# Will this change to a Trainium2 kernel pass its check?

The kernel runs 3 model parts in a row (mamba780, stable3, mt5d) on the 8 cores of one Trainium2 chip. It is written with Tile and Bass and kept as a source tree under src/, which a build step joins into one file. The check builds it, runs it in the instruction-level simulator with the race detector on, and compares the outputs with a reference. The source before the change passes.

## The change

~~~diff
--- a/src/common/consts.py
+++ b/src/common/consts.py
@@ -2,6 +2,7 @@
 from src.common.types import ALU, BF, F32, P
 EPS = (1e-5, 1e-6)
 class Consts:
+    LN_EXP = "natural_log_exp_and_others"
     def __init__(self, core):
         nc, keep = core.nc, core.arena.region("keep")
         self.keep = keep
--- a/src/common/exchange.py
+++ b/src/common/exchange.py
@@ -1,16 +1,16 @@
 from src.common.types import CORES
 GROUP = [list(range(CORES))]
 class Gather:
-    def __init__(self, core, *pairs, patterns=None):
+    def __init__(self, core, *pairs, stream=None):
         self.pairs = pairs
         outs = [dst for dst, _, _ in pairs]
-        with core.tc.collective(replica_groups=GROUP, shared_outs=outs, sems=len(pairs)) as cc:
+        with core.tc.collective(replica_groups=GROUP, shared_outs=outs, sems=len(pairs), stream=stream) as cc:
             incs = [
                 cc.remote_dma_broadcast_einops(dst, src, remote_sem=sem, repeat=pattern or "R p f -> S p R f")
                 for (dst, src, pattern), sem in zip(pairs, cc.sems)
             ]
             for (dst, _, _), sem, inc in zip(pairs, cc.sems, incs):
                 cc.wait_inc(sem, inc, acquire=[dst])
-def gather(core, dst, src, pattern=None):
-    Gather(core, (dst, src, pattern))
+def gather(core, dst, src, pattern=None, stream=None):
+    Gather(core, (dst, src, pattern), stream=stream)
 
--- a/src/common/stream.py
+++ b/src/common/stream.py
@@ -1,5 +1,5 @@
 from concourse import bass
-LONGEST = 2048
+LONGEST = 1536
 def rows_by_partition(src, blocks):
     return src.rearrange("(p j) c -> p j c", j=blocks)
 def rows_by_block(src, width):
--- a/src/main.py
+++ b/src/main.py
@@ -29,7 +29,7 @@
 def tile_stack_mamba780_stable3_mt5d_kernel(tc, ins, outs):
     nc = tc.nc
     with tc.sbuf_pool(name="arena", bufs=1) as sbuf, tc.psum_pool(name="banks", bufs=1) as psum:
-        core = Core(tc, ins, outs, Arena(sbuf, psum), pid=nc.partition_id())
+        core = Core(tc, ins, outs, Arena(sbuf, psum))
         core.consts = Consts(core)
         with tc.manual_schedule():
             schedule.run(core)
--- a/src/mamba780/layer.py
+++ b/src/mamba780/layer.py
@@ -3,6 +3,7 @@
 from src.mamba780 import conv, decay, inproj, mix, outproj
 def front(core, w):
     nc = core.nc
+    nc.scalar.preload_act_table_set(core.consts.LN_EXP)
     xg = inproj.transposed_input(core, w)
     r, spread = inproj.row_scale(core, w)
     dt, step = decay.time_steps(core, w, xg, r)
@@ -21,5 +22,7 @@
     nc.scalar.activation(gate[:], gate[:], ACT.Silu)
     link = mix.masked_link(core, w, u2)
     values = mix.weighted_values(core, w, u2, dt)
-    return mix.mix(core, w, u2, fade, link, values, gate, cols)
+    send = mix.mix(core, w, u2, fade, link, values, gate, cols)
+    nc.scalar.preload_act_table_set(core.consts.LN_EXP)
+    return send
 
--- a/src/mamba780/outproj.py
+++ b/src/mamba780/outproj.py
@@ -21,6 +21,6 @@
     nc.vector.scalar_tensor_tensor(y[:], ps[:], r[:], w.x_cols[:], op0=ALU.mult, op1=ALU.add)
     y0 = core.consts.keep.tile([P, CORES, c.COLS], BF, name="y0")
     gather(core, y0[:], y[:])
-    nc.scalar.dma_start(out=core.outs[0][:, :], in_=y0[:].rearrange("p r f -> p (r f)"))
+    nc.gpsimd.dma_start(out=core.outs[0][:, :], in_=y0[:].rearrange("p r f -> p (r f)"))
     return y0
 
--- a/src/mamba780/plan.py
+++ b/src/mamba780/plan.py
@@ -9,6 +9,12 @@
         self.acts = acts
         self.x = acts.tile([P, c.D], BF, name="m_x")
         stream.load(core, self.x[:], ins["mamba780_x"][:, :])
+        w_u = ins["mamba780_w_u"]
+        self.w_u = mw.tile([P, c.KD, c.VAL], BF, name="m_wu")
+        self.w_pg = mw.tile([P, c.KD, c.PG], BF, name="m_wpg")
+        self.w_z = mw.tile([P, c.KD, c.VAL], BF, name="m_wz")
+        stream.load(core, self.w_pg[:], stream.rows_by_partition(w_u[:, c.INNER : c.INNER + c.PG], c.KD))
+        core.pid = nc.partition_id()
         self.g_a = acts.tile([P, c.KD], BF, name="m_ga")
         stream.small(core, self.g_a[:], ins["mamba780_g_a"].rearrange("(p j) -> p j", j=c.KD))
         self.w_dt = mw.tile([P, c.KD, c.HEADS], BF, name="m_wdt")
@@ -28,12 +34,7 @@
         stream.small(core, self.rows[c.UB * c.TAPS :, :], ins["mamba780_g_o"].rearrange("(m p) -> m p", p=P))
         self.x_cols = acts.tile([P, c.COLS], BF, name="m_xcols")
         stream.small(core, self.x_cols[:], stream.columns(ins["mamba780_x"], core, 0, c.COLS, c.COLS), "gpsimd")
-        self.w_u = mw.tile([P, c.KD, c.VAL], BF, name="m_wu")
-        self.w_pg = mw.tile([P, c.KD, c.PG], BF, name="m_wpg")
-        self.w_z = mw.tile([P, c.KD, c.VAL], BF, name="m_wz")
-        w_u = ins["mamba780_w_u"]
         stream.load(core, self.w_u[:], stream.rows_by_partition(stream.columns(w_u, core, 0, c.VAL, c.VAL), c.KD))
-        stream.load(core, self.w_pg[:], stream.rows_by_partition(w_u[:, c.INNER : c.INNER + c.PG], c.KD))
         stream.load(core, self.w_z[:], stream.rows_by_partition(ins["mamba780_w_z"][:, :], c.KD))
         self.w_o = mw.tile([P, CORES * c.VB, c.COLS], BF, name="m_wo")
         stream.load(core, self.w_o[:], stream.rows_by_block(ins["mamba780_w_o"][:, :], P))
--- a/src/mt5d/layer.py
+++ b/src/mt5d/layer.py
@@ -1,10 +1,7 @@
 from src.common.exchange import Gather
 from src.common.types import BF, CORES, F32, P
-from src.mt5d import attention, mlp, norm, output, selfattn
+from src.mt5d import attention, mlp, norm, output
 from src.mt5d import config as c
-def self_half(core, w, x2, mask, q):
-    h, x = norm.first(core, w, x2)
-    return selfattn.run(core, w, h, x, mask, q)
 def cross_half(core, w, x, keys, values, q):
     h = norm.columns(core, w, x, 1, 1, "t_hc")
     attention.place_queries(core, q, attention.project_queries(core, h, w.w["cq"], 0, "t_cq"))
--- a/src/mt5d/memory.py
+++ b/src/mt5d/memory.py
@@ -23,6 +23,6 @@
     t = w.mem_side.tile
     every_k = t([P, CORES, c.KD * c.MINE_MEM], BF, name="t_ck")
     every_v = t([c.MINE_MEM, CORES, c.D], BF, name="t_cv")
-    Gather(core, (every_k[:], keys[:].rearrange("p m n -> p (m n)"), None), (every_v[:], values[:], None))
+    Gather(core, (every_k[:], keys[:].rearrange("p m n -> p (m n)"), None), (every_v[:], values[:], None), stream="side")
     return every_k, every_v
 
--- a/src/mt5d/selfattn.py
+++ b/src/mt5d/selfattn.py
@@ -25,9 +25,8 @@
     every = t([c.T, 3, CORES, c.COLS], BF, name="t_qkv")
     gather(core, every[:], own[:], "R p n f -> S p n R f")
     return every[:].rearrange("p n r f -> p n (r f)")
-def run(core, w, h, x, mask, q):
+def run(core, w, rows, x, mask, q):
     nc, t = core.nc, w.acts.tile
-    rows = project(core, w, h)
     banks = [core.arena.bank(5 + i, [P, c.KD, c.T], BF, name=f"t_qktps{i}") for i in range(2)]
     for i in range(2):
         for m in range(c.KD):
--- a/src/schedule.py
+++ b/src/schedule.py
@@ -4,48 +4,61 @@
 from src.mt5d import attention as mt5_attention
 from src.mt5d import layer as mt5
 from src.mt5d import memory as mt5_memory
+from src.mt5d import norm as mt5_norm
 from src.mt5d import plan as mt5_plan
 from src.mt5d import selfattn as mt5_self
 from src.stable3 import keys as stable_keys
 from src.stable3 import norm, oproj, qkv, scores, softmax, tables, values
 from src.stable3 import plan as stable_plan
+CHUNK = 5
 def run(core):
     m = mamba_plan.Weights(core)
     s = stable_plan.Weights(core)
     kt = stable_keys.Transposer(core)
     send = mamba.front(core, m)
     every = mamba_out.exchange(core, m, send)
-    kt.pump(6)
     tab = tables.Tables(core, s)
     y0 = mamba_out.project_out(core, m, every)
-    kt.pump(8)
+    kt.pump(CHUNK)
     cached = stable_plan.Values(core)
     x = oproj.doubled(core, s, y0)
     xn = norm.normalized(core, s, y0)
-    kt.pump(3)
     h = norm.transposed(core, s, xn)
     turned = qkv.queries(core, s, tab, h)
     spread = scores.spread_queries(core, s, tab, turned)
+    kt.pump(CHUNK)
     k = qkv.turn_rows(core, s, qkv.project(core, s, h, "k", 5))
     v = qkv.project(core, s, h, "v", 6)
+    out = stable_plan.Output(core)
     own = qkv.own_scores(core, s, turned, k)
-    out = stable_plan.Output(core)
-    kt.pump(stable_keys.UNITS)
-    sc = scores.cache_scores(core, s, kt, spread)
+    sc = scores.CacheScores(core, s, kt, spread)
+    sc.chunk()
+    sc.chunk()
+    for _ in range(4):
+        kt.pump(CHUNK)
+        sc.chunk()
     t = mt5_plan.Weights(core)
+    p, new = softmax.weights(core, s, sc.out, own)
     t.load_qkv()
-    p, new = softmax.weights(core, s, sc, own)
-    mixed = values.mix(core, s, tab, cached, p, new, v)
+    mix = values.Mix(core, s, tab, p, new, v)
+    for i in range(values.CHUNKS):
+        mix.chunk(i, cached)
+        if i:
+            mix.fold(i - 1)
+    mix.fold(values.CHUNKS - 1)
     t.load_memory()
-    x2 = oproj.run(core, s, out, mixed, x)
     for n in ("o", "cq", "co"):
         t.load_square(n)
     t.load_mlp()
+    x2 = oproj.near(core, s, out, mix.out, x)
     mask = mt5_self.causal(core, t)
     q_self, q_cross = (mt5_attention.blank_queries(core, t, n) for n in ("t_qself", "t_qcross"))
+    h, x0 = mt5_norm.first(core, t, x2)
+    rows = mt5_self.project(core, t, h)
+    oproj.far(core, s, out, x, x2)
     keys, vals = mt5_memory.project(core, t)
     keys, vals = mt5_memory.exchange(core, t, keys, vals)
-    xs = mt5.self_half(core, t, x2, mask, q_self)
+    xs = mt5_self.run(core, t, rows, x0, mask, q_self)
     xc = mt5.cross_half(core, t, xs, keys, vals, q_cross)
     mt5.mlp_half(core, t, xc)
 
--- a/src/stable3/oproj.py
+++ b/src/stable3/oproj.py
@@ -6,9 +6,9 @@
 def doubled(core, w, y0):
     flat = y0[:].rearrange("p r f -> p (r f)")
     width = flat.shape[1]
-    x = w.small.tile([c.B, c.D], BF, name="s_x")
-    core.nc.scalar.dma_start(out=x[:, :width], in_=flat[c.FIRST :, :])
-    core.nc.scalar.dma_start(out=x[:, width:], in_=flat[c.FIRST :, : c.D - width])
+    x = core.consts.keep.tile([c.B, c.D], BF, name="s_x")
+    core.nc.gpsimd.dma_start(out=x[:, :width], in_=flat[c.FIRST :, :])
+    core.nc.gpsimd.dma_start(out=x[:, width:], in_=flat[c.FIRST :, : c.D - width])
     return x
 def project(core, w, every, weight, x, first, width, bank, name):
     ps = core.arena.bank(bank, [c.B, width], name=f"s_{name}ps")
@@ -17,16 +17,17 @@
     y = w.late.tile([c.B, width], BF, name=f"s_y{name}")
     core.nc.vector.tensor_tensor(y[:], ps[:], x[:, bass.ds(core.pid * width + first, width)], op=ALU.add)
     return y
-def run(core, w, out, mixed, x):
-    every = w.late.tile([c.E, CORES, c.HEADS * c.B], BF, name="s_every")
+def near(core, w, out, mixed, x):
+    every = w.every = w.late.tile([c.E, CORES, c.HEADS * c.B], BF, name="s_every")
     gather(core, every[:], mixed[:].rearrange("e n b -> e (n b)"))
-    near = project(core, w, every, out.near, x, 0, c.NEAR, 5, "near")
+    own = project(core, w, every, out.near, x, 0, c.NEAR, 5, "near")
     x2 = core.consts.keep.tile([c.B, CORES, c.NEAR], BF, name="x2")
-    gather(core, x2[:], near[:])
-    far = project(core, w, every, out.far, x, c.X2, c.FAR, 6, "far")
+    gather(core, x2[:], own[:])
+    return x2
+def far(core, w, out, x, x2):
+    own = project(core, w, w.every, out.far, x, c.X2, c.FAR, 6, "far")
     rest = w.late.tile([c.B, CORES, c.FAR], BF, name="s_rest")
-    gather(core, rest[:], far[:])
-    core.nc.scalar.dma_start(out=core.outs[1][:, : c.X2], in_=x2[:].rearrange("p r f -> p (r f)"))
-    core.nc.scalar.dma_start(out=core.outs[1][:, c.X2 :], in_=rest[:].rearrange("p r f -> p (r f)"))
-    return x2
+    gather(core, rest[:], own[:], stream="side")
+    core.nc.sync.dma_start(out=core.outs[1][:, : c.X2], in_=x2[:].rearrange("p r f -> p (r f)"))
+    core.nc.sync.dma_start(out=core.outs[1][:, c.X2 :], in_=rest[:].rearrange("p r f -> p (r f)"))
 
--- a/src/stable3/scores.py
+++ b/src/stable3/scores.py
@@ -1,7 +1,8 @@
 from src.common.matmul import BankGroup
-from src.common.types import ACT, ALU, BF, P
+from src.common.types import ACT, ALU, BF, F32, P
 from src.stable3 import config as c
 PAIRS_A_BANK = 16
+PAIRS_A_CHUNK = 8
 def spread_queries(core, w, tables, turned):
     nc = core.nc
     out = w.small.tile([P, len(c.PARTS), c.PAIRS, c.HEADS], BF, name="s_qspread")
@@ -16,24 +17,33 @@
             else:
                 nc.vector.tensor_scalar(out[:, part, :, :], src, mask, None, op0=ALU.mult)
     return out
-def cache_scores(core, w, kt, queries):
-    nc = core.nc
-    out = w.small.tile([P, c.B * c.SLO], name="s_s", dtype=core.consts.ident32[:].dtype)
-    ps = core.arena.bank(5, [P, c.PAIRS, c.COMBOS, c.HEADS], name="s_sps")
-    for bank in range(c.PAIRS // PAIRS_A_BANK):
-        add = BankGroup(nc, PAIRS_A_BANK * c.BLOCKS)
-        for pair in range(bank * PAIRS_A_BANK, (bank + 1) * PAIRS_A_BANK):
+class CacheScores:
+    def __init__(self, core, w, kt, queries):
+        self.core, self.kt, self.queries = core, kt, queries
+        self.out = w.small.tile([P, c.B * c.SLO], F32, name="s_s")
+        self.chunks = 0
+    def chunk(self):
+        pairs = range(self.chunks * PAIRS_A_CHUNK, (self.chunks + 1) * PAIRS_A_CHUNK)
+        bank = pairs[0] // PAIRS_A_BANK
+        if pairs[0] % PAIRS_A_BANK == 0:
+            self.ps = self.core.arena.bank(5 + bank, [P, PAIRS_A_BANK, c.COMBOS, c.HEADS], name=f"s_sps{bank}")
+            self.add = BankGroup(self.core.nc, PAIRS_A_BANK * c.BLOCKS)
+        for pair in pairs:
             for k in range(c.BLOCKS):
                 combos = c.combos(k)
-                add(
-                    ps[:, pair, combos[0] : combos[-1] + 1, :],
-                    kt.block(pair, k),
-                    queries[:, c.FIRST_PART[k] : c.FIRST_PART[k + 1], pair, :],
+                self.add(
+                    self.ps[:, pair % PAIRS_A_BANK, combos[0] : combos[-1] + 1, :],
+                    self.kt.block(pair, k),
+                    self.queries[:, c.FIRST_PART[k] : c.FIRST_PART[k + 1], pair, :],
                 )
-    flat = ps[:].rearrange("p a c n -> p (a c) n")
-    for n in range(c.HEADS):
-        rows = slice(n * c.SHI, (n + 1) * c.SHI)
-        engine = nc.vector.tensor_copy if n % 2 else nc.scalar.copy
-        engine(out[rows, :], flat[rows, :, n])
-    return out
+        self.chunks += 1
+        if pairs[-1] % PAIRS_A_BANK == PAIRS_A_BANK - 1:
+            self._own_heads(bank)
+    def _own_heads(self, bank):
+        nc = self.core.nc
+        flat = self.ps[:].rearrange("p a c n -> p (a c) n")
+        cols = slice(bank * PAIRS_A_BANK * c.COMBOS, (bank + 1) * PAIRS_A_BANK * c.COMBOS)
+        for n in range(c.HEADS):
+            rows = slice(n * c.SHI, (n + 1) * c.SHI)
+            (nc.vector.tensor_copy if n % 2 else nc.scalar.copy)(self.out[rows, cols], flat[rows, :, n])
 
--- a/src/stable3/values.py
+++ b/src/stable3/values.py
@@ -1,45 +1,54 @@
 from src.common.matmul import BankGroup
 from src.common.types import ALU, BF, F32, P
 from src.stable3 import config as c
-PAIRS_A_BANK = 8
-def mix(core, w, tables, values, p, new, v):
-    nc, t, parts = core.nc, w.late.tile, len(c.PARTS)
-    diag = t([c.B, c.HEADS, c.B], BF, name="s_pdiag")
-    for n in range(c.HEADS):
-        nc.vector.tensor_scalar(diag[:, n, :], core.consts.ident[: c.B, : c.B], new[:, n : n + 1], None, op0=ALU.mult)
-    total = core.arena.bank(1, [c.E, c.B, c.HEADS], name="s_lps")
-    add = BankGroup(nc, c.SLO + c.HEADS)
-    by_slo = p[:].rearrange("p (b s) n -> p s b n", s=c.SLO)
-    for s in range(c.SLO):
-        add(total[:], core.consts.ones[:, : c.E], by_slo[:, s, :, :])
-    for n in range(c.HEADS):
-        add(total[:, :, n], core.consts.ones[: c.B, : c.E], diag[:, n, :])
-    folded = core.arena.over("s_qspread", [P, c.PAIRS, parts, c.HEADS], BF, name="s_pv")
-    by_pair = p[:].rearrange("p (a c) n -> p a c n", c=c.COMBOS)
-    for group in range(c.PAIRS // PAIRS_A_BANK):
-        ps = core.arena.bank(2 + group % 3, [P, PAIRS_A_BANK, parts, c.HEADS], name=f"s_pvps{group}")
-        add = BankGroup(nc, PAIRS_A_BANK * c.BLOCKS)
-        pairs = range(group * PAIRS_A_BANK, (group + 1) * PAIRS_A_BANK)
-        for i, pair in enumerate(pairs):
+PAIRS_A_CHUNK = 8
+CHUNKS = c.PAIRS // PAIRS_A_CHUNK
+class Mix:
+    def __init__(self, core, w, tables, p, new, v):
+        nc, t, parts = core.nc, w.late.tile, len(c.PARTS)
+        self.core, self.tables, self.w = core, tables, w
+        self.by_pair = p[:].rearrange("p (a c) n -> p a c n", c=c.COMBOS)
+        diag = t([c.B, c.HEADS, c.B], BF, name="s_pdiag")
+        for n in range(c.HEADS):
+            nc.vector.tensor_scalar(diag[:, n, :], core.consts.ident[: c.B, : c.B], new[:, n : n + 1], None, op0=ALU.mult)
+        total = core.arena.bank(1, [c.E, c.B, c.HEADS], name="s_lps")
+        add = BankGroup(nc, c.SLO + c.HEADS)
+        by_slo = p[:].rearrange("p (b s) n -> p s b n", s=c.SLO)
+        for s in range(c.SLO):
+            add(total[:], core.consts.ones[:, : c.E], by_slo[:, s, :, :])
+        for n in range(c.HEADS):
+            add(total[:, :, n], core.consts.ones[: c.B, : c.E], diag[:, n, :])
+        self.inverse = t([c.E, c.B, c.HEADS], F32, name="s_linv")
+        nc.vector.reciprocal(self.inverse[:], total[:])
+        self.folded = core.arena.over("s_qspread", [P, c.PAIRS, parts, c.HEADS], BF, name="s_pv")
+        self.sums = core.arena.bank(0, [c.E, c.PAIRS, 2, c.HEADS], name="s_ops")
+        self.add = BankGroup(nc, c.HEADS + CHUNKS * parts)
+        by_b = self.sums[:].rearrange("e a b n -> e (a b) n")
+        for n in range(c.HEADS):
+            self.add(by_b[:, :, n], v[:, n, :], diag[:, n, :])
+        self.out = t([c.E, c.HEADS, c.B], BF, name="s_mix")
+    def chunk(self, i, values):
+        core, nc, parts = self.core, self.core.nc, len(c.PARTS)
+        ps = core.arena.bank(2 + i % 3, [P, PAIRS_A_CHUNK, parts, c.HEADS], name=f"s_pvps{i}")
+        add = BankGroup(nc, PAIRS_A_CHUNK * c.BLOCKS)
+        first = i * PAIRS_A_CHUNK
+        pairs = slice(first, first + PAIRS_A_CHUNK)
+        for j in range(PAIRS_A_CHUNK):
             for k in range(c.BLOCKS):
                 combos = c.combos(k)
                 add(
-                    ps[:, i, c.FIRST_PART[k] : c.FIRST_PART[k + 1], :],
-                    values.block(pair, k),
-                    by_pair[:, pair, combos[0] : combos[-1] + 1, :],
+                    ps[:, j, c.FIRST_PART[k] : c.FIRST_PART[k + 1], :],
+                    values.block(first + j, k),
+                    self.by_pair[:, first + j, combos[0] : combos[-1] + 1, :],
                 )
-        mask = tables.holds[:].unsqueeze(1).unsqueeze(3).to_broadcast([P, PAIRS_A_BANK, parts, c.HEADS])
-        nc.vector.tensor_tensor(folded[:, pairs[0] : pairs[-1] + 1, :, :], ps[:], mask, op=ALU.mult)
-    sums = core.arena.bank(0, [c.E, c.PAIRS, 2, c.HEADS], name="s_ops")
-    add = BankGroup(nc, parts + c.HEADS)
-    for part, (k, combo) in enumerate(c.PARTS):
-        add(sums[:, :, combo // c.SLO, :], tables.fold[:, k, :], folded[:, :, part, :])
-    by_b = sums[:].rearrange("e a b n -> e (a b) n")
-    for n in range(c.HEADS):
-        add(by_b[:, :, n], v[:, n, :], diag[:, n, :])
-    inverse = t([c.E, c.B, c.HEADS], F32, name="s_linv")
-    nc.vector.reciprocal(inverse[:], total[:])
-    out = t([c.E, c.HEADS, c.B], BF, name="s_mix")
-    nc.vector.tensor_tensor(out[:].rearrange("e n b -> e b n"), by_b, inverse[:], op=ALU.mult)
-    return out
+        mask = self.tables.holds[:].unsqueeze(1).unsqueeze(3).to_broadcast([P, PAIRS_A_CHUNK, parts, c.HEADS])
+        nc.vector.tensor_tensor(self.folded[:, pairs, :, :], ps[:], mask, op=ALU.mult)
+    def fold(self, i):
+        nc, first = self.core.nc, i * PAIRS_A_CHUNK
+        pairs, bs = slice(first, first + PAIRS_A_CHUNK), slice(2 * first, 2 * (first + PAIRS_A_CHUNK))
+        for part, (k, combo) in enumerate(c.PARTS):
+            self.add(self.sums[:, pairs, combo // c.SLO, :], self.tables.fold[:, k, :], self.folded[:, pairs, part, :])
+        by_b = self.sums[:].rearrange("e a b n -> e (a b) n")
+        dst = self.out[:].rearrange("e n b -> e b n")[:, bs, :]
+        nc.vector.tensor_tensor(dst, by_b[:, bs, :], self.inverse[:, bs, :], op=ALU.mult)
 
~~~

## Review

Nothing has been read yet. The change touches tiles, the use of PSUM banks, collective streams and DMA queues, and adds two activation table preloads. Which files make up src/, so that each touched piece can be opened?

~~~text
$ wc -l src/*
    1 src/NAME
  206 src/build.py
   47 src/common/arena.py
   25 src/common/consts.py
   14 src/common/core.py
   15 src/common/exchange.py
    9 src/common/matmul.py
   15 src/common/norms.py
   15 src/common/softmax.py
   12 src/common/stream.py
    9 src/common/transpose.py
   10 src/common/types.py
   35 src/main.py
   14 src/mamba780/config.py
   22 src/mamba780/conv.py
   34 src/mamba780/decay.py
   42 src/mamba780/inproj.py
   24 src/mamba780/layer.py
   50 src/mamba780/mix.py
   25 src/mamba780/outproj.py
   39 src/mamba780/plan.py
   66 src/mt5d/attention.py
   17 src/mt5d/config.py
   28 src/mt5d/layer.py
   27 src/mt5d/memory.py
   27 src/mt5d/mlp.py
   40 src/mt5d/norm.py
   21 src/mt5d/output.py
   35 src/mt5d/plan.py
   39 src/mt5d/selfattn.py
   50 src/schedule.py
   24 src/stable3/config.py
   28 src/stable3/keys.py
   17 src/stable3/layer.py
   38 src/stable3/norm.py
   31 src/stable3/oproj.py
   67 src/stable3/plan.py
   42 src/stable3/qkv.py
   38 src/stable3/scores.py
   31 src/stable3/softmax.py
   44 src/stable3/tables.py
   44 src/stable3/values.py
 1417 total
~~~

The list shows 42 files; src/common/arena.py (47 lines) is likely where memory is placed. How does the arena place tiles, regions and banks, and what does over() do with a named tile that another tile still uses?

~~~text
$ cat -n src/common/arena.py | sed -n '1,47p'
1	from src.common.types import BF, BYTES, F32
2	BANK = 2048
3	SBUF_PLAN = {
4	    "kt": (0, 71_680),
5	    "vc": (71_680, 51_200),
6	    "vlast": (61_440, 10_240),
7	    "l1": (71_680, 51_200),
8	    "wqkv": (122_880, 38_400),
9	    "so": (122_880, 20_480),
10	    "l2b": (143_360, 17_920),
11	    "mw": (161_280, 33_952),
12	    "l2": (161_280, 33_952),
13	    "keep": (195_232, 17_248),
14	    "tw": (0, 61_440),
15	    "tm": (71_680, 51_200),
16	    "l3": (161_280, 33_952),
17	}
18	def size_of(shape, dtype):
19	    need = BYTES[dtype]
20	    for n in shape[1:]:
21	        need *= n
22	    return -(-need // 32) * 32
23	class Region:
24	    def __init__(self, arena, name):
25	        self.arena, self.name = arena, name
26	        self.at, self.size = SBUF_PLAN[name]
27	        self.end = self.at + self.size
28	    def tile(self, shape, dtype=BF, name=None):
29	        need = size_of(shape, dtype)
30	        assert self.at + need <= self.end, f"region {self.name} is full at {name}: {need} > {self.end - self.at}"
31	        offset, self.at = self.at, self.at + need
32	        return self.arena.place(offset, shape, dtype, name)
33	class Arena:
34	    def __init__(self, sbuf, psum):
35	        self.sbuf, self.psum = sbuf, psum
36	        self.places = {}
37	    def region(self, name):
38	        return Region(self, name)
39	    def place(self, offset, shape, dtype, name):
40	        self.places[name] = (offset, size_of(shape, dtype))
41	        return self.sbuf.tile(list(shape), dtype, offset=offset, name=name)
42	    def over(self, old, shape, dtype=BF, name=None):
43	        at, size = self.places[old]
44	        assert size_of(shape, dtype) <= size, f"{name} does not fit over {old}"
45	        return self.place(at, shape, dtype, name)
46	    def bank(self, first, shape, dtype=F32, name=None):
47	        return self.psum.tile(list(shape), dtype, offset=first * BANK, name=name)
~~~

This look goes with the arena one. How does src/stable3/plan.py place the regions for weights, cached values and the output, and which queue loads each of them?

~~~text
$ cat -n src/stable3/plan.py | sed -n '1,67p'
1	from src.common import stream
2	from src.common.types import BF, P
3	from src.stable3 import config as c
4	CHUNK = 16
5	class Weights:
6	    def __init__(self, core):
7	        ins, nc = core.ins, core.nc
8	        region = core.arena.region("wqkv")
9	        small = self.small = core.arena.region("l2")
10	        self.late = core.arena.region("l2b")
11	        self.w = {}
12	        for n in ("q", "k", "v"):
13	            w = self.w[n] = region.tile([P, c.KD, c.COLS], BF, name="s_w" + n)
14	            for first, blocks in c.GROUPS:
15	                rows = ins["stable3_w_" + n][first * P : (first + blocks) * P, :]
16	                stream.load(core, w[:, first : first + blocks, :], stream.rows_by_partition(rows, blocks))
17	        self.gains = small.tile([P, 2, c.KD], BF, name="s_gains")
18	        for i, n in enumerate(("g_a", "b_a")):
19	            for first, blocks in c.GROUPS:
20	                src = ins["stable3_" + n][first * P : (first + blocks) * P].rearrange("(p j) -> p j", j=blocks)
21	                stream.small(core, self.gains[:, i, first : first + blocks], src, "gpsimd")
22	        self.turn = small.tile([c.E, 3], BF, name="s_turn")
23	        nc.gpsimd.memset(self.turn[:, 0:1], 1.0)
24	        nc.gpsimd.memset(self.turn[:, 1:], 0.0)
25	        cos, sin = (ins["stable3_" + n].rearrange("o e -> e o") for n in ("cos", "sin"))
26	        h = c.HALF
27	        for rows, col, src in ((0, 0, cos), (h, 0, cos), (h, 1, sin), (0, 2, sin)):
28	            stream.small(core, self.turn[rows : rows + h, col : col + 1], src, "gpsimd")
29	        self.angles = small.tile([c.B, 2, c.HALF], BF, name="s_angles")
30	        for i, n in enumerate(("cos", "sin")):
31	            stream.small(core, self.angles[:, i, :], ins["stable3_" + n][0, :].partition_broadcast(c.B), "gpsimd")
32	def cache_view(cache, first, count):
33	    return cache[first : first + count].rearrange("b h (p s) e -> (h p) b (s e)", s=c.SLO)
34	SLOT = CHUNK * c.SLO * c.E * 2
35	class Keys:
36	    def __init__(self, core):
37	        self.core, self.at = core, core.arena.region("kt").at
38	        self.raw = []
39	        for i in range(c.B // CHUNK):
40	            t = core.arena.place(self.at + (i + 1) * SLOT, [P, CHUNK, c.SLO * c.E], BF, f"s_kin{i}")
41	            stream.load(core, t[:], cache_view(core.ins["stable3_k_past"], i * CHUNK, CHUNK))
42	            self.raw.append(t)
43	    def transposed_chunk(self, i):
44	        return self.core.arena.place(self.at + i * SLOT, [P, CHUNK // 2 * c.BLOCKS, P], BF, f"s_kt{i}")
45	class Values:
46	    def __init__(self, core):
47	        region = core.arena.region("vc")
48	        self.chunks = []
49	        for i in range(c.B // CHUNK):
50	            if i == c.B // CHUNK - 1:
51	                region = core.arena.region("vlast")
52	            t = region.tile([P, CHUNK, c.SLO * c.E], BF, name=f"s_v{i}")
53	            stream.load(core, t[:], cache_view(core.ins["stable3_v_past"], i * CHUNK, CHUNK))
54	            self.chunks.append(t)
55	    def block(self, pair, k):
56	        first = pair * 2 % CHUNK
57	        t = self.chunks[pair * 2 // CHUNK]
58	        return t[:, first : first + 2, :].rearrange("p b f -> p (b f)")[:, k * P : (k + 1) * P]
59	class Output:
60	    def __init__(self, core):
61	        region = core.arena.region("so")
62	        w_o = core.ins["stable3_w_o"]
63	        self.near = region.tile([c.E, c.D // c.E, c.NEAR], BF, name="s_wnear")
64	        self.far = region.tile([c.E, c.D // c.E, c.FAR], BF, name="s_wfar")
65	        for t, first, width in ((self.near, 0, c.NEAR), (self.far, c.X2, c.FAR)):
66	            src = stream.columns(w_o, core, first, width, width).rearrange("(h e) c -> e h c", e=c.E)
67	            stream.load(core, t[:], src)
~~~

The arena tracks no lifetimes: place() and bank() request a tile at a fixed byte offset, place() also records that offset and the size by name, and vlast (61440 to 71680) lies within kt (0 to 71680). How does the transposer consume raw key chunks per unit, and when does it place transposed chunks?

~~~text
$ cat -n src/stable3/keys.py | sed -n '1,28p'
1	from src.common.transpose import transpose
2	from src.common.types import BF, P
3	from src.stable3 import config as c
4	from src.stable3 import plan
5	PER_BANK = 8
6	CHUNK_BLOCKS = plan.CHUNK // 2 * c.BLOCKS
7	UNITS = c.PAIRS * c.BLOCKS // PER_BANK
8	class Transposer:
9	    def __init__(self, core):
10	        self.core, self.keys = core, plan.Keys(core)
11	        self.done, self.chunks = 0, []
12	    def block(self, pair, k):
13	        i = pair * c.BLOCKS + k
14	        return self.chunks[i // CHUNK_BLOCKS][:, i % CHUNK_BLOCKS, :]
15	    def pump(self, units):
16	        nc = self.core.nc
17	        for _ in range(min(units, UNITS - self.done)):
18	            first = self.done * PER_BANK
19	            chunk, at = divmod(first, CHUNK_BLOCKS)
20	            if at == 0:
21	                self.chunks.append(self.keys.transposed_chunk(chunk))
22	            flat = self.keys.raw[chunk][:].rearrange("p b f -> p (b f)")
23	            ps = self.core.arena.bank(self.done % 2, [P, PER_BANK, P], BF, name=f"s_ktps{self.done}")
24	            for j in range(PER_BANK):
25	                transpose(self.core, ps[:, j, :], flat[:, (at + j) * P : (at + j + 1) * P])
26	            dst = self.chunks[chunk][:, at : at + PER_BANK, :]
27	            (nc.scalar.copy if self.done % 5 in (1, 3) else nc.vector.tensor_copy)(dst, ps[:])
28	            self.done += 1
~~~

The plan showed raw chunk i at slot i+1 and s_kt chunk i at slot i. What are B, SLO, E, BLOCKS, PAIRS and PARTS, so that slot offsets and matmul counts can be worked out?

~~~text
$ cat -n src/stable3/config.py | sed -n '1,24p'
1	from src.common.types import CORES, P
2	B = 96
3	FIRST = P - B
4	D = 2560
5	HEADS = 32 // CORES
6	E = 80
7	COLS = HEADS * E
8	GROUPS = ((0, 8), (8, 4), (12, 8))
9	KD = 20
10	HALF = 10
11	SLO = 4
12	SHI = 32
13	PAIRS = B // 2
14	BLOCKS = 5
15	COMBOS = 8
16	SCALE = 0.111803399
17	EPS = 1e-6
18	NEAR = 96
19	FAR = 224
20	X2 = CORES * NEAR
21	def combos(k):
22	    return range(P * k // E, (P * k + P - 1) // E + 1)
23	PARTS = [(k, combo) for k in range(BLOCKS) for combo in combos(k)]
24	FIRST_PART = [sum(len(combos(j)) for j in range(k)) for k in range(BLOCKS + 1)]
~~~

240 blocks make 30 units of 8, five to a 40-block chunk; SLOT is 16*4*80*2 = 10240 bytes, so s_v5 at 61440 lies exactly on s_kin5, read by units 25 to 29. Nothing read yet shows the accumulation flags. How does BankGroup set start and stop, given that values.Mix reads the sums bank before the group ends?

~~~text
$ cat -n src/common/matmul.py | sed -n '1,9p'
1	class BankGroup:
2	    def __init__(self, nc, total):
3	        self.nc, self.total, self.done = nc, total, 0
4	    def __call__(self, out, lhsT, rhs):
5	        first, self.done = self.done == 0, self.done + 1
6	        return self.nc.tensor.matmul(out, lhsT=lhsT, rhs=rhs, start=first, stop=self.done == self.total, skip_group_check=True)
7	def chain(nc, out, pairs):
8	    for i, (lhsT, rhs) in enumerate(pairs):
9	        nc.tensor.matmul(out, lhsT=lhsT, rhs=rhs, start=i == 0, stop=i == len(pairs) - 1)
~~~

The last results did not show how Tile orders a tile placed over another. Which docs lines speak of manual_schedule, offsets, releases or deadlock?

~~~text
$ grep -rnE 'manual_schedule|offset=|deadlock|stream=|in program order|released' docs
(library or docs, not printed)
~~~

The grep pointed to docs/trainium-docs/programming-models/02-tile.md lines 48 to 65 for offsets and 184 for the manual schedule. How far do the waits of an overlapping tile reach, especially users of the earlier tile that come later in the kernel?

~~~text
$ cat -n docs/trainium-docs/programming-models/02-tile.md | sed -n '46,68p'
(library or docs, not printed)
~~~

That grep also pointed to lines 184 and 194 of 02-tile.md, which the offset section does not cover. What does a manual schedule guarantee, and what does it say of cycles?

~~~text
$ cat -n docs/trainium-docs/programming-models/02-tile.md | sed -n '180,225p'
(library or docs, not printed)
~~~

02-tile.md says that, for tiles placed with offset=, the first write to a tile is held until every tile that was written before it on the same bytes has been used for the last time, and that inside a manual_schedule region without engines= each engine issues its instructions in written order. s_gains is the first l2 tile, at 161280, where mw also starts. Which mamba tile is first in mw, before and after?

~~~text
$ cat -n src/mamba780/plan.py | sed -n '1,39p'
1	from concourse import bass
2	from src.common import stream
3	from src.common.types import BF, CORES, F32, P
4	from src.mamba780 import config as c
5	class Weights:
6	    def __init__(self, core):
7	        ins, nc = core.ins, core.nc
8	        mw, acts = core.arena.region("mw"), core.arena.region("l1")
9	        self.acts = acts
10	        self.x = acts.tile([P, c.D], BF, name="m_x")
11	        stream.load(core, self.x[:], ins["mamba780_x"][:, :])
12	        self.g_a = acts.tile([P, c.KD], BF, name="m_ga")
13	        stream.small(core, self.g_a[:], ins["mamba780_g_a"].rearrange("(p j) -> p j", j=c.KD))
14	        self.w_dt = mw.tile([P, c.KD, c.HEADS], BF, name="m_wdt")
15	        stream.load(core, self.w_dt[:], stream.rows_by_partition(ins["mamba780_w_dt"][:, :], c.KD))
16	        self.per_head = acts.tile([P, 3, c.HEADS], BF, name="m_heads")
17	        for i, name in enumerate(("dt_bias", "a_log", "skip")):
18	            stream.small(core, self.per_head[:, i, :], ins["mamba780_" + name][:].partition_broadcast(P))
19	        self.rows = acts.tile([c.UB * c.TAPS + c.VB, P], BF, name="m_rows")
20	        taps = ins["mamba780_taps"]
21	        for m in range(c.UB):
22	            src = (
23	                stream.columns(taps, core, m * P, c.VAL, P)
24	                if m < c.VB
25	                else taps[:, c.INNER + (m - c.VB) * P : c.INNER + (m - c.VB + 1) * P]
26	            )
27	            stream.small(core, self.rows[m * c.TAPS : (m + 1) * c.TAPS, :], src, "gpsimd")
28	        stream.small(core, self.rows[c.UB * c.TAPS :, :], ins["mamba780_g_o"].rearrange("(m p) -> m p", p=P))
29	        self.x_cols = acts.tile([P, c.COLS], BF, name="m_xcols")
30	        stream.small(core, self.x_cols[:], stream.columns(ins["mamba780_x"], core, 0, c.COLS, c.COLS), "gpsimd")
31	        self.w_u = mw.tile([P, c.KD, c.VAL], BF, name="m_wu")
32	        self.w_pg = mw.tile([P, c.KD, c.PG], BF, name="m_wpg")
33	        self.w_z = mw.tile([P, c.KD, c.VAL], BF, name="m_wz")
34	        w_u = ins["mamba780_w_u"]
35	        stream.load(core, self.w_u[:], stream.rows_by_partition(stream.columns(w_u, core, 0, c.VAL, c.VAL), c.KD))
36	        stream.load(core, self.w_pg[:], stream.rows_by_partition(w_u[:, c.INNER : c.INNER + c.PG], c.KD))
37	        stream.load(core, self.w_z[:], stream.rows_by_partition(ins["mamba780_w_z"][:, :], c.KD))
38	        self.w_o = mw.tile([P, CORES * c.VB, c.COLS], BF, name="m_wo")
39	        stream.load(core, self.w_o[:], stream.rows_by_block(ins["mamba780_w_o"][:, :], P))
~~~

The same question needs the engines that work inside the mamba front, because the s_gains loads are written on gpsimd before it. Which lines of src/ use gpsimd, collectives or their sections?

~~~text
$ grep -rnE 'gpsimd|gather\(|Gather\(|collective\(|iota|partition_id' src
src/main.py:32:        core = Core(tc, ins, outs, Arena(sbuf, psum), pid=nc.partition_id())
src/stable3/tables.py:9:        nc.gpsimd.memset(grid[:], 1.0)
src/stable3/tables.py:11:        nc.gpsimd.affine_select(out=grid[:], in_=grid[:], pattern=steps, compare_op=ALU.is_ge, fill=0.0, base=0, channel_multiplier=1)
src/stable3/tables.py:13:        nc.gpsimd.affine_select(
src/stable3/tables.py:19:            nc.gpsimd.tensor_copy(self.holds[:, c.FIRST_PART[k] : c.FIRST_PART[k + 1]], grid[:, k, combos[0] : combos[-1] + 1])
src/stable3/tables.py:21:        nc.gpsimd.tensor_copy(self.spread[:], ident[: c.E, : c.E].unsqueeze(1).to_broadcast([c.E, c.COMBOS, c.E]))
src/stable3/tables.py:33:        nc.gpsimd.memset(shifts[:], 0.0)
src/stable3/tables.py:35:            nc.gpsimd.affine_select(
src/stable3/plan.py:21:                stream.small(core, self.gains[:, i, first : first + blocks], src, "gpsimd")
src/stable3/plan.py:23:        nc.gpsimd.memset(self.turn[:, 0:1], 1.0)
src/stable3/plan.py:24:        nc.gpsimd.memset(self.turn[:, 1:], 0.0)
src/stable3/plan.py:28:            stream.small(core, self.turn[rows : rows + h, col : col + 1], src, "gpsimd")
src/stable3/plan.py:31:            stream.small(core, self.angles[:, i, :], ins["stable3_" + n][0, :].partition_broadcast(c.B), "gpsimd")
src/stable3/softmax.py:17:    nc.gpsimd.memset(out[:], 0.0)
src/stable3/oproj.py:22:    gather(core, every[:], mixed[:].rearrange("e n b -> e (n b)"))
src/stable3/oproj.py:25:    gather(core, x2[:], near[:])
src/stable3/oproj.py:28:    gather(core, rest[:], far[:])
src/mamba780/plan.py:27:            stream.small(core, self.rows[m * c.TAPS : (m + 1) * c.TAPS, :], src, "gpsimd")
src/mamba780/plan.py:30:        stream.small(core, self.x_cols[:], stream.columns(ins["mamba780_x"], core, 0, c.COLS, c.COLS), "gpsimd")
src/mamba780/conv.py:12:    core.nc.gpsimd.memset(u[:, :, :PAD], 0.0)
src/mamba780/outproj.py:8:    gather(core, every[:], send[:])
src/mamba780/outproj.py:23:    gather(core, y0[:], y[:])
src/common/consts.py:20:        nc.gpsimd.affine_select(
src/common/exchange.py:7:        with core.tc.collective(replica_groups=GROUP, shared_outs=outs, sems=len(pairs)) as cc:
src/common/exchange.py:14:def gather(core, dst, src, pattern=None):
src/common/exchange.py:15:    Gather(core, (dst, src, pattern))
src/mt5d/selfattn.py:11:    nc.gpsimd.memset(later[:], 0.0)
src/mt5d/selfattn.py:12:    nc.gpsimd.affine_select(
src/mt5d/selfattn.py:26:    gather(core, every[:], own[:], "R p n f -> S p n R f")
src/mt5d/output.py:8:    nc.gpsimd.tensor_copy(by_block[:], every[:].rearrange("p r (j q) -> p j r q", q=c.MINE))
src/mt5d/output.py:18:    gather(core, every[:], y[:])
src/mt5d/layer.py:20:    Gather(
src/mt5d/mlp.py:21:    gather(core, every[:], hid[:].rearrange("p m t -> p (m t)"))
src/mt5d/plan.py:12:            stream.small(core, self.gains[:, i, :], ins["mt5d_" + n].rearrange("(p j) -> p j", j=c.KD), "gpsimd")
src/mt5d/memory.py:26:    Gather(core, (every_k[:], keys[:].rearrange("p m n -> p (m n)"), None), (every_v[:], values[:], None))
src/mt5d/attention.py:10:    core.nc.gpsimd.memset(out[:], 0.0)
~~~

The same question also needs the order of the front. How do the functions in mamba780/layer.py follow each other, and where do w_u, w_pg and w_z get their last use?

~~~text
$ cat -n src/mamba780/layer.py | sed -n '1,24p'
1	from src.common.types import ACT, BF, P
2	from src.mamba780 import config as c
3	from src.mamba780 import conv, decay, inproj, mix, outproj
4	def front(core, w):
5	    nc = core.nc
6	    xg = inproj.transposed_input(core, w)
7	    r, spread = inproj.row_scale(core, w)
8	    dt, step = decay.time_steps(core, w, xg, r)
9	    cols = inproj.channel_rows(core, w)
10	    val = inproj.project(core, w, xg, w.w_u, c.VB, 4, "m_ups")
11	    diag = conv.tap_diagonals(core, w, cols)
12	    u = conv.padded(core, w)
13	    body = slice(conv.PAD, conv.PAD + c.T)
14	    fade = decay.decay(core, w, step)
15	    inproj.scaled(core, u[:, : c.VB, body], val, spread)
16	    pg = inproj.project(core, w, xg, w.w_pg, c.UB - c.VB, 5, "m_pgps")
17	    inproj.scaled(core, u[:, c.VB :, body], pg, spread)
18	    u2 = conv.convolve(core, w, u, diag)
19	    gate = w.acts.tile([P, c.VB, c.T], BF, name="m_gate")
20	    inproj.scaled(core, gate[:], inproj.project(core, w, xg, w.w_z, c.VB, 7, "m_zps"), spread)
21	    nc.scalar.activation(gate[:], gate[:], ACT.Silu)
22	    link = mix.masked_link(core, w, u2)
23	    values = mix.weighted_values(core, w, u2, dt)
24	    return mix.mix(core, w, u2, fade, link, values, gate, cols)
~~~

The five mw tiles keep one size sum, so m_wo keeps its offset, while s_gains now lies over m_wu instead of m_wdt. layer.py line 10 is m_wu's reader. No printed line states that LONGEST must divide a row, and none states how an open PSUM group is read; both questions stay open. Everything else that was traced resolves into orders that can run. Does the check accept the changed kernel?

## Verdict

1. In mw, m_wu replaces m_wdt at 161280, under s_gains. Its reader is layer.py line 10; the front's gpsimd work, the memset in conv.padded, is written at line 12, so no cycle appears. The sum of the mw tiles ahead of m_wo is unchanged, so m_wo keeps its offset.
2. s_v5 (61440) lies over s_kin5, read by units 25 to 29. Tile's first-write wait holds it; the loads behind it are likely needed only after unit 29. The pumps 5+5+4*5 give 30 units, and two chunks use exactly the 80 blocks of units 0 to 9.
3. s_x would have crossed l3, which shares 161280 with l2. It moves to keep; s_every, s_wfar and s_rest lie below 161280, clear of tw, tm and l3.
4. Score banks 5, 6 and 7 each take 16*8*4*4 = 2048 bytes. The sums bank 0 and total bank 1 see no later key unit, and chunks use banks 2 to 4.
5. Open: fold reads bank 0 before stop (the count 4+6*12 matches), the 1536 limit, and the table preload. They weigh most, and likely cause no failure.

Forecast: passes.

## The check

~~~text
tile_stack_mamba780_stable3_mt5d.py: 39 modules, 1268 lines
Relative error of output 0 in the simulator: 4.059e-03
Relative error of output 1 in the simulator: 5.106e-03
Relative error of output 2 in the simulator: 7.867e-03
1 passed
~~~

## What the pass rests on

The run passed, so the three open points did no harm. The safety rests on s_x leaving l2, since oproj.far reads it after mt5 tiles exist. Which tiles does mt5d/plan.py place ahead of those of norm.first?

~~~text
$ cat -n src/mt5d/plan.py | sed -n '1,35p'
1	from src.common import stream
2	from src.common.types import BF, CORES, P
3	from src.mt5d import config as c
4	class Weights:
5	    def __init__(self, core):
6	        self.core, ins = core, core.ins
7	        self.region, self.mem_side = core.arena.region("tw"), core.arena.region("tm")
8	        self.acts = core.arena.region("l3")
9	        self.w = {}
10	        self.gains = core.consts.keep.tile([P, 3, c.KD], BF, name="t_gains")
11	        for i, n in enumerate(("g_a", "g_c", "g_m")):
12	            stream.small(core, self.gains[:, i, :], ins["mt5d_" + n].rearrange("(p j) -> p j", j=c.KD), "gpsimd")
13	    def load_qkv(self):
14	        w = self.w["qkv"] = self.region.tile([P, 3, c.KD, c.COLS], BF, name="t_wqkv")
15	        for i, n in enumerate("qkv"):
16	            stream.load(self.core, w[:, i, :, :], stream.rows_by_partition(self.core.ins["mt5d_w_" + n][:, :], c.KD))
17	    def load_memory(self):
18	        self.mem = self.mem_side.tile([c.MINE_MEM, c.D], BF, name="t_mem")
19	        stream.load(self.core, self.mem[:], self.core.ins["mt5d_mem"][:, :])
20	        for n in ("ck", "cv"):
21	            self._square(n, True)
22	    def load_square(self, n):
23	        self._square(n, n == "cq")
24	    def load_mlp(self):
25	        core = self.core
26	        for n in ("gate", "up"):
27	            w = self.w[n] = self.region.tile([P, c.KD, c.HID], BF, name="t_w" + n)
28	            stream.load(core, w[:], stream.rows_by_partition(core.ins["mt5d_w_" + n][:, :], c.KD))
29	        w = self.w["down"] = self.region.tile([P, CORES * c.HB, c.COLS], BF, name="t_wdown")
30	        stream.load(core, w[:], stream.rows_by_block(core.ins["mt5d_w_down"][:, :], P))
31	    def _square(self, n, by_partition):
32	        w = self.w[n] = self.region.tile([P, c.KD, c.D], BF, name="t_w" + n)
33	        src = self.core.ins["mt5d_w_" + n][:, :]
34	        view = stream.rows_by_partition(src, c.KD) if by_partition else stream.rows_by_block(src, P)
35	        stream.load(self.core, w[:], view)
~~~

The blank query tiles also come before norm.first. Which shapes and which region does attention.blank_queries give them, and which engine writes them first?

~~~text
$ cat -n src/mt5d/attention.py | sed -n '1,18p'
1	from src.common.matmul import chain
2	from src.common.softmax import softmax_rows
3	from src.common.transpose import transpose
4	from src.common.types import ALU, BF, F32, P
5	from src.mt5d import config as c
6	WIDE = c.ROWS + 24
7	PT_PER_BANK = 4
8	def blank_queries(core, w, name):
9	    out = w.acts.tile([P, c.GROUPS, 3 * WIDE], BF, name=name)
10	    core.nc.gpsimd.memset(out[:], 0.0)
11	    return out
12	def place_queries(core, out, src):
13	    nc = core.nc
14	    cells = out[:].rearrange("p g (m w) -> p g m w", w=WIDE)
15	    for half in range(2):
16	        rows = slice(half * c.E, (half + 1) * c.E)
17	        part = src[rows, :, :].rearrange("p (g m) q -> p g m q", g=c.GROUPS)
18	        (nc.scalar.copy if half else nc.vector.tensor_copy)(cells[rows, :, :, half * c.MINE : (half + 1) * c.MINE], part)
~~~

Offsets in l3 need the mt5 sizes. What are T, D, KD, MINE and ROWS in mt5d/config.py, so that the overlap with an s_x in l2 can be summed?

~~~text
$ cat -n src/mt5d/config.py | sed -n '1,17p'
1	from src.common.types import CORES, P
2	T = 96
3	MINE = T // CORES
4	D = 768
5	KD = D // P
6	HEADS = 12
7	E = 64
8	GROUPS = 2
9	ROWS = HEADS // GROUPS * MINE
10	MEM = 640
11	MINE_MEM = MEM // CORES
12	HID = 2048 // CORES
13	HB = HID // P
14	COLS = D // CORES
15	SCALE = 0.125
16	EPS = 1e-6
17	MASKED = -1e30
~~~

l3 starts with t_later 192, t_pick 160, t_qself and t_qcross 1152 each, t_ss and t_r 32 each, t_junk 1536: t_xn spans 4256 to 5792. In l2, 3616 bytes precede s_x, which would span 3616 to 8736. Does the build refuse s_x there?

The change reads s_x in oproj.far, after norm.first has written tiles of l3, and it moves s_x from l2 to keep because l2 and l3 share bytes from 161280 on. With s_x back in l2, t_xn at 4256 to 5792 lies over s_x at 3616 to 8736. The vector write of t_xn must then wait for the last use of s_x, the vector add of oproj.far, which the manual schedule places later on the same engine and which follows the queue behind t_xn. Tile's scheduler should find the cycle and refuse the build.

~~~diff
--- a/src/stable3/oproj.py
+++ b/src/stable3/oproj.py
@@ -6,7 +6,7 @@
 def doubled(core, w, y0):
     flat = y0[:].rearrange("p r f -> p (r f)")
     width = flat.shape[1]
-    x = core.consts.keep.tile([c.B, c.D], BF, name="s_x")
+    x = w.small.tile([c.B, c.D], BF, name="s_x")
     core.nc.gpsimd.dma_start(out=x[:, :width], in_=flat[c.FIRST :, :])
     core.nc.gpsimd.dma_start(out=x[:, width:], in_=flat[c.FIRST :, : c.D - width])
     return x
~~~

Deadlock at the build: Tile's scheduler likely names a wait for a tile slot or a release between an mt5 tile of l3, such as t_junk or t_xn, and s_x.

~~~text
tile_stack_mamba780_stable3_mt5d.py: 39 modules, 1268 lines
E   concourse.bass_interp.DeadlockException: Deadlock detected!
E   Tile t_junk_1802 (needed by I-1803, InstActivation from src/common/norms.py:7) is waiting for a slot of tag 'offset=164000 bytes=1536 bufs=1 align_bytes=32' of pool 'arena' (bufs=1); live tiles on the bytes of that tag's free slots: s_x_606.
E   Tile t_qkv_1835 (needed by I-1836, InstRemoteDMABroadcastHostgenTriggerAnt from src/common/exchange.py:7) is waiting for a slot of tag 'offset=169088 bytes=4608 bufs=1 align_bytes=32' of pool 'arena' (bufs=1); live tiles on the bytes of that tag's free slots: s_x_606.
E   If tiles on the same bytes must be live at the same time, give one of them other bytes, for example with offset= or a larger ring window.
Core 0 deadlocked waiting for tile slot t_junk_1802 (space=SB, bytes=196608, tag=Some("offset=164000 bytes=1536 bufs=1 align_bytes=32_arena_95")) in I-1803
Core 0 deadlocked waiting for tile slot t_qkv_1835 (space=SB, bytes=589824, tag=Some("offset=169088 bytes=4608 bufs=1 align_bytes=32_arena_95")) in I-1836
(cores stuck: [0]; every core's waits and its program are in check.log)
1 failed
~~~

## Why

The change writes oproj.far, the last reader of s_x, behind norm.first and places s_x in keep, from 195232 on, clear of l3. Regions l2 and l3 both start at 161280. By 02-tile.md, the first write of a tile placed with offset= waits for the last use of earlier-written tiles on its bytes. With s_x back in l2, Tile's scheduler refused the build: t_junk (offset 164000) and t_qkv (169088) waited while s_x was live. That run bears out the move of s_x; the runs do not isolate the other edits, such as the side stream or LONGEST. Here s_x held in l2 with its last read written ahead of the l3 tiles (the source before) and in keep with that read behind them, and failed in l2 with that read behind t_junk.

Read before the verdict: src/common/arena.py:1-47, src/stable3/plan.py:1-67, src/stable3/keys.py:1-28, src/stable3/config.py:1-24, src/common/matmul.py:1-9, docs/trainium-docs/programming-models/02-tile.md:46-68, docs/trainium-docs/programming-models/02-tile.md:180-225, src/mamba780/plan.py:1-39, src/mamba780/layer.py:1-24.
